# Will this change to a Trainium2 kernel pass its check?

The kernel runs 4 model parts in a row (aimv2, gmlpb, mamba370, rnnt) on the 8 cores of one Trainium2 chip. It is written with Tile and Bass and kept as a source tree under src/, which a build step joins into one file. The check builds it, runs it in the instruction-level simulator with the race detector on, and compares the outputs with a reference. The source before the change passes.

## The change

~~~diff
--- a/src/aimv2/back.py
+++ b/src/aimv2/back.py
@@ -7,7 +7,7 @@
 def project(env, before=()):
     w, mix, xo, ones, cols = env["a.wo"], env["a.mixr"], env["a.xoT"], env["c.ones"], env["a.cols"]
     x1 = env.keep("a.x1", [128, K, OWN], F32)
-    h2 = env.keep("a.h2", [128, K, OWN], BF16)
+    h2 = env.kept["a.h2"] = [env.tile("a.h2", [128, OWN], BF16) for _ in range(K)]
     rstd = env.tile("a.rstd", [128, OWN], F32)
     sqs = [env.tile("a.sq", [128, OWN], BF16) for _ in range(3)]
     g = env["a.vec"]["g_m"]
@@ -15,7 +15,7 @@
         for step in before:
             step(sec)
         cw, cmix, cxo, cones, crstd = sec.cell(w), sec.cell(mix), sec.cell(xo), sec.cell(ones), sec.cell(rstd)
-        cx1, csq, ch2 = [sec.part(x1) for _ in range(K)], [sec.cell(t) for t in sqs], [sec.part(h2) for _ in range(K)]
+        cx1, csq = sec.parts(x1, K), [sec.cell(t) for t in sqs]
         banks = [(env.banks[b], sec.bank(env.banks[b])) for b in range(4, 8)]
         ss, css = banks[3][0][:, 0:OWN], banks[3][1]
         def total(j):
@@ -33,50 +33,52 @@
         sec.do("act", [], [crstd], "activation", out=rstd[:], in_=rstd[:], func=ACT.Exp, scale=-0.5)
         sec.eng["act"].preload_act_table(ACT.Silu)
         for j in range(K):
-            sec.do("dve", [cx1[j], crstd, sec.cell(cols)], [ch2[j]], "scalar_tensor_tensor", out=h2[:, j, :], in0=x1[:, j, :], scalar=g[:, j : j + 1], in1=rstd[:], op0=ALU.mult, op1=ALU.mult)
+            sec.do("dve", [cx1[j], crstd, sec.cell(cols)], [sec.cell(h2[j])], "scalar_tensor_tensor", out=h2[j][:], in0=x1[:, j, :], scalar=g[:, j : j + 1], in1=rstd[:], op0=ALU.mult, op1=ALU.mult)
 def hidden(env, chunks, first, last, filler):
     h2 = env["a.h2"]
     hid = env.keep("a.hid", [128, HID, OWN], BF16) if first == 0 else env["a.hid"]
     acts = [env.tile("a.silu", [128, OWN], F32) for _ in range(3)]
     wide = WIDE
     with Section(env, f"ffn{first}", ("pe", "act", "dve")) as sec:
-        ch2, chid, cact = sec.cell(h2), [sec.part(hid) for _ in range(HID)], [sec.cell(t) for t in acts]
+        ch2, chid, cact = [sec.cell(t) for t in h2], sec.parts(hid, HID), [sec.cell(t) for t in acts]
         banks = [(env.banks[b], sec.bank(env.banks[b])) for b in range(6)]
         for m in range(first, last):
             pair, at = chunks[m * 128 // wide], m * 128 % wide
             cpair = [sec.cell(t) for t in pair]
             for n in range(2):
                 ps, cps = banks[2 * (m % 3) + n]
-                sec.pe([cpair[n], ch2], [cps], product(ps[:, 0:OWN], [(pair[n][:, k, at : at + 128], h2[:, k, :]) for k in range(K)]))
+                calls = product(ps[:, 0:OWN], [(pair[n][:, k, at : at + 128], h2[k][:]) for k in range(K)])
+                if m == 0 and n == 0:
+                    for k, call in enumerate(calls):
+                        sec.pe([cpair[n], ch2[k]], [cps], [call])
+                else:
+                    sec.pe([cpair[n], *ch2], [cps], calls)
             (gate, cgate), (up, cup) = banks[2 * (m % 3)], banks[2 * (m % 3) + 1]
             sec.do("act", [cgate], [cact[m % 3]], "activation", out=acts[m % 3][:], in_=gate[:, 0:OWN], func=ACT.Silu)
             sec.do("dve", [cup, cact[m % 3]], [chid[m]], "tensor_tensor", out=hid[:, m, :], in0=up[:, 0:OWN], in1=acts[m % 3][:], op=ALU.mult)
             for step in filler.take(4):
                 step(sec)
 def down(env, first, last):
-    hid, ws, x1, ident = env["a.hid"], env["a.wdown"], env["a.x1"], env["c.ident"]
+    hid, ws, x1 = env["a.hid"], env["a.wdown"], env["a.x1"]
     if first == 0:
-        env.keep("a.yT", [128, K, OWN], BF16)
-        env.keep("a.yAB", [AB, DIM], BF16)
-        env.keep("a.yC", [OWN - AB, DIM], BF16)
-    y, rows = env["a.yT"], (env["a.yAB"], env["a.yC"])
-    with Section(env, f"down{first}", ("pe", "act", "dve")) as sec:
-        chid, cx1, cid = sec.cell(hid), sec.cell(x1), sec.cell(ident)
+        env.kept["a.yT"] = [env.tile("a.yT", [128, OWN], BF16) for _ in range(K)]
+    with Section(env, f"down{first}", ("pe", "dve")) as sec:
         cws = [(w, lo, hi, sec.cell(w)) for w, lo, hi in ws]
-        cy, crows = [sec.part(y) for _ in range(K)], [sec.cell(r) for r in rows]
-        banks = [(env.banks[b], sec.bank(env.banks[b])) for b in range(8)]
         for j in range(first, last):
-            ps, cps = banks[6 + j % 2]
+            ps, cps, y = env.banks[6 + j % 2], sec.bank(env.banks[6 + j % 2]), env["a.yT"][j]
             calls = product(ps[:, 0:OWN], [(w[:, k, 128 * j : 128 * (j + 1)], hid[:, lo + k, :]) for w, lo, hi, _ in cws for k in range(hi - lo)])
-            sec.pe([chid, *(c for *_, c in cws)], [cps], calls)
-            sec.do("dve", [cps, cx1], [cy[j]], "tensor_tensor", out=y[:, j, :], in0=ps[:, 0:OWN], in1=x1[:, j, :], op=ALU.add)
-        for n, (lo, hi) in enumerate(HEAD):
-            ps, cps = banks[n]
-            tr = ps[0 : hi - lo].bitcast(BF16)[:, 0 : 128 * (last - first)].rearrange("p (j d) -> p j d", d=128)
-            sec.pe([cid, *cy[first:last]], [cps], flips([tr[:, j - first, :] for j in range(first, last)], [y[:, j, lo:hi] for j in range(first, last)], ident[:]))
-            out = rows[n][:, 128 * first : 128 * last].rearrange("p (j d) -> p j d", d=128)
-            if n == 0:
-                sec.do("dve", [cps], [crows[n]], "tensor_copy", out=out, in_=tr)
-            else:
-                sec.do("act", [cps], [crows[n]], "copy", out=out, in_=tr)
+            sec.pe([sec.cell(hid), *(c for *_, c in cws)], [cps], calls)
+            sec.do("dve", [cps, sec.cell(x1)], [sec.cell(y)], "tensor_tensor", out=y[:], in0=ps[:, 0:OWN], in1=x1[:, j, :], op=ALU.add)
+def rows(env, which, first, last, bank):
+    (lo, hi), key, ident, ys = HEAD[which], ("a.yAB", "a.yC")[which], env["c.ident"], env["a.yT"]
+    out = env[key] if key in env.kept else env.keep(key, [hi - lo, DIM], BF16)
+    with Section(env, f"rows{which}{first}", ("pe", "act", "dve")) as sec:
+        ps, cps = env.banks[bank], sec.bank(env.banks[bank])
+        tr = ps[0 : hi - lo].bitcast(BF16)[:, 0 : 128 * (last - first)].rearrange("p (j d) -> p j d", d=128)
+        sec.pe([sec.cell(ident), *(sec.cell(y) for y in ys[first:last])], [cps], flips([tr[:, j - first, :] for j in range(first, last)], [y[:, lo:hi] for y in ys[first:last]], ident[:]))
+        dest = out[:, 128 * first : 128 * last].rearrange("p (j d) -> p j d", d=128)
+        if which == 0 and first == 0:
+            sec.do("dve", [cps], [sec.cell(out)], "tensor_copy", out=dest, in_=tr)
+        else:
+            sec.do("act", [cps], [sec.cell(out)], "copy", out=dest, in_=tr)
 
--- a/src/aimv2/plan.py
+++ b/src/aimv2/plan.py
@@ -2,9 +2,9 @@
 from src.aimv2.weights import CHUNKS, DOWN, WIDE
 from src.common.arena import Bank, Buf
 from src.common.tokens import OWN
-DOWN_FIRST = ("a.attend", "a.wo", "a.f2", "a.f2")
+DOWN_FIRST = ("a.attend", "a.f0", "a.f0", "a.f2")
 LAST = ("a.f0", "a.f1", "a.f1", "a.f2", "a.f3", "a.f3")
-EARLY = 3
+FIRST = ("a.embed", "a.embed", "a.embed", "a.attend", "a.attend", "a.f0")
 BUFS = [
     Buf("a.x", 2048, "a.embed", "a.embed", bufs=10),
     Buf("a.xn", 2048, "a.embed", "a.embed", bufs=3),
@@ -29,12 +29,12 @@
     Buf("a.x1", K * OWN * 4, "a.wo", "a.emit"),
     Buf("a.sq", OWN * 2, "a.wo", "a.wo", bufs=3),
     Buf("a.rstd", OWN * 4, "a.wo", "a.wo"),
-    Buf("a.h2", K * OWN * 2, "a.wo", "a.f3"),
+    Buf("a.h2", OWN * 2, "a.wo", "a.f3", bufs=K),
     Buf("a.silu", OWN * 4, "a.f0", "a.f3", bufs=3),
     Buf("a.hid", HID * OWN * 2, "a.f0", "a.emit"),
-    Buf("a.yT", K * OWN * 2, "a.down", "g.out"),
-    Buf("a.yAB", 2048, "a.down", "g.out"),
-    Buf("a.yC", 2048, "a.down", "g.out"),
+    Buf("a.yT", OWN * 2, "a.down", "g.out", bufs=K),
+    Buf("a.yAB", 2048, "a.down", "m.out"),
+    Buf("a.yC", 2048, "a.down", "m.out"),
     Buf("a.ga", K * 2, "a.embed", "a.embed"),
     Buf("a.cols", K * 4, "a.embed", "a.wo"),
     Buf("a.cols.raw", 256, "a.embed", "a.wo"),
@@ -42,7 +42,7 @@
 for _c in range(CHUNKS):
     _wide = min(WIDE, HID * 128 - WIDE * _c)
     for _n in ("gate", "up"):
-        BUFS.append(Buf(f"a.w{_n}{_c}", K * _wide * 2, "a.embed" if _c < EARLY else "a.attend", LAST[_c]))
+        BUFS.append(Buf(f"a.w{_n}{_c}", K * _wide * 2, FIRST[_c], LAST[_c]))
 for _n in range(DOWN):
     BUFS.append(Buf(f"a.wdown{_n}", -(-HID // DOWN) * 2048, DOWN_FIRST[_n], "a.emit"))
 BANKS = [
--- a/src/gmlpb/inner.py
+++ b/src/gmlpb/inner.py
@@ -14,29 +14,30 @@
         stats, row = env.tile("g.stat", [OWN, 1, 6], F32), env.tile("g.row", [OWN, 4], F32)
         sec.do("dve", [sec.cell(x)], [sec.cell(stats)], "bn_stats", out=stats[:, 0, :], in_=x[:, 0:512])
         layer_norm_steps(env, sec, n[:], sec.cell(n), x[:, 0:512], sec.cell(x), stats, row)
-def side(env):
-    n, vec, bias, w, ident, ones = env["g.n"], env["g.vec"], env["g.bias"], env["g.wside"], env["c.ident"], env["c.ones"]
+def flip(env):
+    n, vec, bias, ident, ones = env["g.n"], env["g.vec"], env["g.bias"], env["c.ident"], env["c.ones"]
     h = env.keep("g.h", [128, K, OWN], BF16)
-    raw = env.tile("g.side", [OWN, HALF], BF16)
-    sent = env.keep("g.sent", [OWN, HALF], BF16)
-    with Section(env, "gside", ("pe", "act", "dve", "pool")) as sec:
-        banks = [(env.banks[b], sec.bank(env.banks[b])) for b in range(4)]
-        cvec, cbias, cones, ch = sec.cell(env["g.cols"]), sec.cell(bias), sec.cell(ones), [sec.part(h) for _ in range(K)]
-        chunks = HALF // FREE
-        for c in range(chunks):
-            ps, bank = banks[c]
-            sec.pe([cones, cbias], [bank], [("matmul", (ps[0:OWN, :],), dict(lhsT=ones[0:1, 0:OWN], rhs=bias[:, HALF + FREE * c : HALF + FREE * (c + 1)], start=True, stop=False))])
-        ps, bank = banks[3]
+    with Section(env, "gflip", ("pe", "dve")) as sec:
+        ps, bank = env.banks[4], sec.bank(env.banks[4])
         tr = ps[:].bitcast(BF16)[:, 0 : K * OWN].rearrange("p (k t) -> p k t", k=K)
         sec.pe([sec.cell(n), sec.cell(ident)], [bank], flips([tr[:, k, :] for k in range(K)], [n[:, 128 * k : 128 * (k + 1)] for k in range(K)], ident[0:OWN, 0:OWN]))
         for k in range(K):
             g, b = vec["g"][:, k : k + 1], vec["b"][:, k : k + 1]
-            sec.do("dve", [bank, cvec], [ch[k]], "tensor_scalar", out=h[:, k, :], in0=tr[:, k, :], scalar1=g, scalar2=b, op0=ALU.mult, op1=ALU.add)
+            sec.do("dve", [bank, sec.cell(env["g.cols"])], [sec.part(h)], "tensor_scalar", out=h[:, k, :], in0=tr[:, k, :], scalar1=g, scalar2=b, op0=ALU.mult, op1=ALU.add)
+        for c in range(HALF // FREE):
+            ps, bank = env.banks[c], sec.bank(env.banks[c])
+            sec.pe([sec.cell(ones), sec.cell(bias)], [bank], [("matmul", (ps[0:OWN, :],), dict(lhsT=ones[0:1, 0:OWN], rhs=bias[:, HALF + FREE * c : HALF + FREE * (c + 1)], start=True, stop=False))])
+def side(env):
+    w, h = env["g.wside"], env["g.h"]
+    raw = env.tile("g.side", [OWN, HALF], BF16)
+    sent = env.keep("g.sent", [OWN, HALF], BF16)
+    chunks = HALF // FREE
+    with Section(env, "gside", ("pe", "act", "dve", "pool")) as sec:
         stats, row = env.tile("g.stat", [OWN, chunks, 6], F32), env.tile("g.row", [OWN, 4], F32)
-        craw, cstats = [sec.part(raw) for _ in range(chunks)], sec.cell(stats)
+        craw, cstats = sec.parts(raw, chunks), sec.cell(stats)
         for c in range(chunks):
-            ps, bank = banks[c]
-            sec.pe([*ch, sec.cell(w)], [bank], [("matmul", (ps[0:OWN, :],), dict(lhsT=h[:, k, :], rhs=w[:, k, FREE * c : FREE * (c + 1)], start=False, stop=k == K - 1)) for k in range(K)])
+            ps, bank = env.banks[c], sec.bank(env.banks[c])
+            sec.pe([sec.cell(h), sec.cell(w)], [bank], [("matmul", (ps[0:OWN, :],), dict(lhsT=h[:, k, :], rhs=w[:, k, FREE * c : FREE * (c + 1)], start=False, stop=k == K - 1)) for k in range(K)])
             sec.do("act", [bank], [craw[c]], "activation", out=raw[:, FREE * c : FREE * (c + 1)], in_=ps[0:OWN, :], func=ACT.Gelu_apprx_tanh)
             sec.do("dve", [craw[c]], [cstats], "bn_stats", out=stats[:, c, :], in_=raw[:, FREE * c : FREE * (c + 1)])
         layer_norm_steps(env, sec, sent[:], sec.cell(sent), raw[:], craw, stats, row)
--- a/src/gmlpb/outer.py
+++ b/src/gmlpb/outer.py
@@ -37,7 +37,7 @@
                 ks = range(U // 2 * n, U // 2 * (n + 1))
                 sec.pe([halves[n], cell(w)], [bank], [("matmul", (ps[:, 0:OWN],), dict(lhsT=w[:, k, 128 * j : 128 * (j + 1)], rhs=prod[:, k, :], start=False, stop=k == U - 1)) for k in ks])
                 if n:
-                    sec.do("dve", [bank, cell(x)], [sec.part(y)], "tensor_tensor", out=y[:, j, :], in0=ps[:, 0:OWN], in1=x[:, j, 0:OWN], op=ALU.add)
+                    sec.do("dve", [bank, cell(x[j])], [sec.part(y)], "tensor_tensor", out=y[:, j, :], in0=ps[:, 0:OWN], in1=x[j][:, 0:OWN], op=ALU.add)
 def rows(env):
     y, ident = env["g.yT"], env["c.ident"]
     out = env.keep("g.y", [OWN, DIM], BF16)
--- a/src/gmlpb/plan.py
+++ b/src/gmlpb/plan.py
@@ -9,8 +9,8 @@
     Buf("g.cols.raw", 256, "a.embed", "a.f0"),
     Buf("g.fcols", 4 * 4, "a.embed", "g.out"),
     Buf("g.fcols.raw", 192, "a.embed", "a.f0"),
-    Buf("g.praw", 8 * TOKENS * 2, "a.embed", "a.attend"),
-    Buf("g.perm", TOKENS * 2, "a.embed", "a.wo", bufs=8),
+    Buf("g.praw", 6 * TOKENS * 2, "a.embed", "a.attend"),
+    Buf("g.perm", TOKENS * 2, "a.embed", "a.wo", bufs=6),
     Buf("g.wpos", 8 * TOKENS * 2, "a.wo", "g.pos"),
     Buf("g.bpos", TOKENS * 2, "a.embed", "g.in"),
     Buf("g.bpos0", TOKENS * 2, "a.embed", "a.attend"),
@@ -27,6 +27,6 @@
     Buf("g.back", HALF * 2, "g.in", "g.out"),
     Buf("g.prod", HALF * 2, "g.out", "g.out"),
     Buf("g.yT", K * OWN * 2, "g.out", "r.rec"),
-    Buf("g.y", DIM * 2, "g.out", "m.proj"),
+    Buf("g.y", DIM * 2, "m.in", "m.out"),
 ]
 
--- a/src/gmlpb/weights.py
+++ b/src/gmlpb/weights.py
@@ -21,34 +21,31 @@
     nc.sync.dma_start(out=w[:], in_=ins["gmlpb_w_out0"][:].rearrange("(k p) m -> p k m", p=OWN))
 def load_positions(env):
     nc, w, b = env.nc, env.ins["gmlpb_w_pos0"], env.ins["gmlpb_b_pos0"]
-    rows = nc.dram_tensor("g_wpos", [8, OWN, TOKENS], BF16)
-    nc.sync.dma_start(out=rows[:, 0 : tokens.GRID].rearrange("s (i j) d -> s i j d", i=tokens.STEPS), in_=tokens.grid(w))
-    for name in ("tail", "b"):
-        _, at, n = tokens.RUNS[name]
-        nc.sync.dma_start(out=rows[:, at : at + n], in_=tokens.run(w, name))
+    tiles = TOKENS // 128
+    raw = env.tile("g.praw", [128, tiles, TOKENS], BF16)
+    nc.sync.dma_start(out=raw[:], in_=w[:].rearrange("(a p) s -> p a s", p=128))
     plain, bpos = env.tile("g.bpos0", [OWN, TOKENS], BF16), env.keep("g.bpos", [OWN, 8, OWN], BF16)
     nc.sync.dma_start(out=plain[:], in_=b[:].rearrange("t d -> (t d)").partition_broadcast(OWN))
-    raw = env.tile("g.praw", [OWN, 8, TOKENS], BF16)
-    nc.sync.dma_start(out=raw[:], in_=rows[:].rearrange("s t d -> t s d"))
-    env.kept["g.perm"] = [env.tile("g.perm", [OWN, 8, OWN], BF16) for _ in range(8)]
+    env.kept["g.perm"] = [env.tile("g.perm", [128, 8, OWN], BF16) for _ in range(tiles)]
     def permute(sec, perm, src, cell):
         for o, i in tokens.spread(perm, src, 0, TOKENS):
-            sec.do("pool", [sec.cell(cell)], [sec.cell(perm)], "tensor_copy", out=o, in_=i)
-    steps = [lambda sec, r=r, perm=perm: permute(sec, perm, raw[:, r, :], raw) for r, perm in enumerate(env["g.perm"])]
+            sec.do("pool", [sec.cell(cell)], [sec.part(perm)], "tensor_copy", out=o, in_=i)
+    steps = [lambda sec, a=a, perm=perm: permute(sec, perm, raw[:, a, :], raw) for a, perm in enumerate(env["g.perm"])]
     return steps + [lambda sec: permute(sec, bpos, plain, plain)]
 def positions(env):
     w = env.keep("g.wpos", [OWN, 8, 8, OWN], BF16)
     shift = env.keep("g.shift", [OWN, FT, SPLIT, TOKENS // SPLIT], F32)
     ident, ones, cols = env["c.ident"], env["c.ones"], env["g.fcols"]
     flat = w[:].rearrange("p s r t -> p s (r t)")
-    def flip(sec, r):
-        perm, (ps, bank) = env["g.perm"][r], (env.banks[r % 4], sec.bank(env.banks[r % 4]))
-        tr = ps[0:OWN].bitcast(BF16)[:, 0 : 8 * OWN].rearrange("p (s t) -> p s t", s=8)
-        sec.pe([sec.cell(perm), sec.cell(ident)], [bank], flips([tr[:, s, :] for s in range(8)], [perm[:, s, :] for s in range(8)], ident[0:OWN, 0:OWN]))
-        if r % 2:
-            sec.do("dve", [bank], [sec.cell(w)], "tensor_copy", out=w[:, :, r, :], in_=tr)
-        else:
-            sec.do("act", [bank], [sec.cell(w)], "copy", out=w[:, :, r, :], in_=tr)
+    def flip(sec, s):
+        perms, (ps, bank) = env["g.perm"], (env.banks[s % 4], sec.bank(env.banks[s % 4]))
+        tr = ps[0:OWN].bitcast(BF16)[:, 0:TOKENS]
+        sec.pe([*(sec.cell(p) for p in perms), sec.cell(ident)], [bank], flips([tr[:, 128 * a : 128 * (a + 1)] for a in range(len(perms))], [p[:, s, :] for p in perms], ident[:]))
+        for n, (o, i) in enumerate(tokens.spread(w[:, s], tr, 0, TOKENS)):
+            if (s + (n > 0)) % 2:
+                sec.do("dve", [bank], [sec.part(w)], "tensor_copy", out=o, in_=i)
+            else:
+                sec.do("act", [bank], [sec.part(w)], "copy", out=o, in_=i)
     def sums(sec, n):
         ps, bank = env.banks[n], sec.bank(env.banks[n])
         width = TOKENS // SPLIT
--- a/src/mamba370/leave.py
+++ b/src/mamba370/leave.py
@@ -12,7 +12,7 @@
     t = env.tile("m.t", [128, KJ, OWN], F32)
     cols = ps[:, 0 : KJ * OWN].rearrange("p (j t) -> p j t", j=KJ)
     sec.do("dve", [sec.bank(ps), sec.cell(rstd)], [sec.cell(t)], "tensor_tensor", out=t[:], in0=cols, in1=rstd[:].unsqueeze(1).to_broadcast([128, KJ, OWN]), op=ALU.mult)
-    sec.do("dve", [sec.cell(t), sec.cell(x)], [sec.part(y)], "tensor_tensor", out=y[:, KJ * half : KJ * (half + 1), :], in0=t[:], in1=x[:, :, 0:OWN], op=ALU.add)
+    sec.do("dve", [sec.cell(t), sec.cell(x)], [sec.cell(y)], "tensor_tensor", out=y[:, KJ * half : KJ * (half + 1), :], in0=t[:], in1=x[:, :, 0:OWN], op=ALU.add)
 def project(env):
     got, ones = env["m.got"][:].rearrange("p r f t -> p (r f) t"), env["c.ones"]
     env.keep("m.yT", [128, NJ, OWN], BF16)
@@ -27,13 +27,11 @@
                 rstd_wide(env, sec, rstd, ps[:, 0:OWN], bank, INNER)
         add(env, sec, 0)
 def rest(env):
-    return [lambda sec, j=j: tile(env, sec, j) for j in range(KJ, NJ)] + [lambda sec: add(env, sec, 1)]
-def rows(env):
-    y, ident = env["m.yT"], env["c.ident"]
-    out = env.keep("m.y", [OWN, DIM], BF16)
-    with Section(env, "mrows", ("pe", "act")) as sec:
-        ps, bank = env.banks[3], sec.bank(env.banks[3])
-        tr = ps[0:OWN].bitcast(BF16).rearrange("p (j d) -> p j d", j=NJ)
-        sec.pe([sec.cell(y), sec.cell(ident)], [bank], flips([tr[:, j, :] for j in range(NJ)], [y[:, j, :] for j in range(NJ)], ident[:]))
-        sec.do("act", [bank], [sec.cell(out)], "copy", out=out[:].rearrange("p (j d) -> p j d", j=NJ), in_=tr)
+    y, ident, out = env["m.yT"], env["c.ident"], env.keep("m.y", [OWN, DIM], BF16)
+    def rows(sec, half):
+        ps, js = env.banks[1 + half], range(KJ * half, KJ * (half + 1))
+        tr = ps[0:OWN].bitcast(BF16)[:, 0 : 128 * KJ].rearrange("p (j d) -> p j d", j=KJ)
+        sec.pe([sec.cell(y), sec.cell(ident)], [sec.bank(ps)], flips([tr[:, j - js[0], :] for j in js], [y[:, j, :] for j in js], ident[:]))
+        sec.do("act", [sec.bank(ps)], [sec.part(out)], "copy", out=out[:, 128 * js[0] : 128 * (js[0] + KJ)].rearrange("p (j d) -> p j d", j=KJ), in_=tr)
+    return [lambda sec, j=j: tile(env, sec, j) for j in range(KJ, NJ)] + [lambda sec: add(env, sec, 1)] + [lambda sec, h=h: rows(sec, h) for h in range(2)]
 
--- a/src/mamba370/plan.py
+++ b/src/mamba370/plan.py
@@ -2,16 +2,16 @@
 from src.mamba370.config import DIM, KJ, KO, OWN, OWN_HEADS, PACK, T, TAPS, TOKENS, UT, VAL, VT
 UCOLS = UT * 128
 BUFS = [
-    Buf("m.wz", 2 * KJ * VAL * 2, "a.f2", "a.f3"),
-    Buf("m.wu", 2 * KJ * UCOLS * 2, "a.f2", "a.f3"),
-    Buf("m.wdt", 2 * KJ * OWN_HEADS * 2, "a.f2", "a.f3"),
-    Buf("m.wtmp", UCOLS * 4, "a.f2", "a.f3", bufs=2),
-    Buf("m.wze", KJ * VAL * 2, "a.f2", "m.proj"),
-    Buf("m.wue", KJ * UCOLS * 2, "a.f2", "m.proj"),
+    Buf("m.wz", 2 * KJ * VAL * 2, "a.f2", "g.pos"),
+    Buf("m.wu", 2 * KJ * UCOLS * 2, "a.f2", "g.pos"),
+    Buf("m.wdt", 2 * KJ * OWN_HEADS * 2, "a.f2", "g.pos"),
+    Buf("m.wtmp", UCOLS * 4, "a.f2", "g.pos", bufs=2),
+    Buf("m.wze", KJ * VAL * 2, "g.in", "m.proj"),
+    Buf("m.wue", KJ * UCOLS * 2, "g.in", "m.proj"),
     Buf("m.wdte", KJ * OWN_HEADS * 2, "a.f2", "m.proj"),
     Buf("m.wo", KO * DIM * 2, "g.in", "r.rec"),
     Buf("m.cols", 64 * 4, "a.f0", "m.out"),
-    Buf("m.cols.raw", 256, "a.f0", "a.f3"),
+    Buf("m.cols.raw", 256, "a.f0", "g.in"),
     Buf("m.conv", UT * TAPS * 256, "a.f2", "m.proj"),
     Buf("m.dskip", VT * 256, "g.in", "m.ssm"),
     Buf("m.dtb", 16, "a.f0", "m.proj"),
@@ -40,6 +40,6 @@
     Buf("m.rstd", OWN * 4, "m.out", "r.rec"),
     Buf("m.t", KJ * OWN * 4, "m.out", "r.rec", bufs=2),
     Buf("m.yT", DIM // 128 * OWN * 2, "m.out", "r.head"),
-    Buf("m.y", DIM * 2, "m.out", "r.head"),
+    Buf("m.y", DIM * 2, "r.rec", "r.head"),
 ]
 
--- a/src/rnnt/plan.py
+++ b/src/rnnt/plan.py
@@ -7,7 +7,7 @@
     Buf("r.wup", K * UP * 2, "g.pos", "r.head"),
     Buf("r.wdown", U * DIM * 2, "g.pos", "r.head"),
     Buf("r.bias", (GATES + UP + 2 * DIM) * 2, "g.in", "r.head"),
-    Buf("r.bup", UP * 2, "m.ssm", "r.head"),
+    Buf("r.bup", UP * 2, "m.in", "r.head"),
     Buf("r.shift", K * 2, "g.in", "r.rec"),
     Buf("r.cols", 16 * 4, "g.in", "r.head"),
     Buf("r.cols.raw", 256, "g.in", "m.ssm"),
--- a/src/schedule.py
+++ b/src/schedule.py
@@ -35,59 +35,66 @@
     aimv2_weights.qkv(env)
     embed.load(env, 3, 10)
     aimv2_weights.wo(env)
-    aimv2_weights.gate_up(env, 0, 1)
     permute = gmlpb_weights.load_positions(env)
+    aimv2_weights.gate_up(env, 0, 2)
     own = embed.own_rows(env)
     vectors = gmlpb_weights.vectors(env)
-    aimv2_weights.gate_up(env, 1, aimv2_plan.EARLY)
+    aimv2_weights.gate_up(env, 2, 3)
     heads = embed.exchange(env)
     front.run(env, Filler(permute))
-    aimv2_weights.gate_up(env, aimv2_plan.EARLY, aimv2_weights.CHUNKS)
-    aimv2_weights.down(env, 0, 2)
+    aimv2_weights.gate_up(env, 3, 5)
+    aimv2_weights.down(env, 0, 1)
     heads.send(env["a.mix"][:])
     env.whole_banks()
     flip, shift = gmlpb_weights.positions(env)
     back.project(env, [env["a.vec"].step] + own + flip)
     mamba_weights.vectors(env)
+    aimv2_weights.gate_up(env, 5, 6)
+    aimv2_weights.down(env, 1, 3)
     side = inner.exchange(env)
-    back.hidden(env, env["a.chunks"], 0, 12, Filler([env["m.vec"].step], vectors))
-    aimv2_weights.down(env, 2, 4)
+    back.hidden(env, env["a.chunks"], 0, 12, Filler(vectors))
+    aimv2_weights.down(env, 3, 4)
     mamba_weights.load(env)
-    back.hidden(env, env["a.chunks"], 12, 22, Filler(mamba_weights.fold(env)))
+    back.hidden(env, env["a.chunks"], 12, 22, Filler())
     gmlpb_weights.load(env)
     mamba_weights.load_out(env)
     states = rnnt_weights.vectors(env)
     rnnt_weights.load(env, ("w_in", "w_back"))
     back.down(env, 0, 4)
+    back.rows(env, 0, 0, 4, 0)
     inner.norm(env)
-    back.down(env, 4, 8)
+    back.down(env, 4, 6)
+    inner.flip(env)
+    back.down(env, 6, 8)
     inner.side(env)
     side.send(env["g.sent"][:].rearrange("p (s f) -> p s f", s=8))
     mixed = outer.exchange(env)
     inner.main_half(env)
-    run_steps(env, "late", shift + mamba_weights.late(env) + states)
+    run_steps(env, "late", shift + [env["m.vec"].step] + mamba_weights.late(env) + states)
     rnnt_weights.load(env, ("w_o", "w_mup", "w_mdown"))
     outer.mix(env)
     mixed.send(env["g.mixed"][:].rearrange("p r f t -> p r (f t)"))
     rows = enter.exchange(env)
+    run_steps(env, "fold", mamba_weights.fold(env))
+    back.rows(env, 0, 4, 8, 0)
+    back.rows(env, 1, 0, 8, 1)
     outer.project(env)
     enter.norm(env)
     rows.send(env["m.own"][:].rearrange("p k t -> p (k t)"))
-    emit.store(env)
     gated = mixer.exchange(env)
+    run_steps(env, "rfold", rnnt_weights.fold(env))
     outer.rows(env)
     project.run(env)
     mixer.run(env)
     gated.send(env["m.prod"][:].rearrange("p r f t -> p r (f t)"))
-    run_steps(env, "rfold", rnnt_weights.fold(env))
+    emit.store(env)
+    Store(env, 1, [(96, 512)]).send([(env["g.y"][:], 0, ("grid", "tail", "b"))])
     leave.project(env)
-    Store(env, 1, [(96, 512)]).send([(env["g.y"][:], 0, ("grid", "tail", "b"))])
     recur.run(env, Filler(leave.rest(env)))
+    Store(env, 2, [(64, 1024)]).send([(env["m.y"][:], 0, ("grid", "tail"))])
     y3 = Store(env, 3, [(60, 512)])
     rnnt_head.head(env)
     y3.send([(env["r.y"][:], 0, ("grid",))])
-    leave.rows(env)
-    Store(env, 2, [(64, 1024)]).send([(env["m.y"][:], 0, ("grid", "tail"))])
 def run_steps(env, name, steps):
     with Section(env, name, ("pe", "act", "dve", "pool")) as sec:
         for step in steps:
~~~

## Review

The diff moves buffer lifetimes in four plan files and reorders src/schedule.py. This first look asks how src/schedule.py, the file of the largest reordering, opens the run and what it calls around the changed lines, including the imports and the Filler and Store uses.

~~~text
$ cat -n src/schedule.py | sed -n '1,80p'
1	from contextlib import ExitStack
2	from src.aimv2 import back, embed, emit, front, plan as aimv2_plan, weights as aimv2_weights
3	from src.common import consts, norms
4	from src.common.arena import Arena, Buf
5	from src.common.env import Env
6	from src.common.filler import Filler
7	from src.common.section import Section
8	from src.common.store import Store
9	from src.gmlpb import inner, outer, plan as gmlpb_plan, weights as gmlpb_weights
10	from src.mamba370 import enter, leave, mixer, plan as mamba_plan, project, weights as mamba_weights
11	from src.rnnt import head as rnnt_head, plan as rnnt_plan, recur, weights as rnnt_weights
12	STAGES = """a.embed a.attend a.wo a.f0 a.f1 a.f2 a.f3 a.down a.emit g.in g.pos g.out m.in m.proj m.ssm m.out r.in r.rec r.head end""".split()
13	SHARED = [
14	    Buf("c.ident", 256, "a.embed", "end"),
15	    Buf("c.ones", 256, "a.embed", "end"),
16	    Buf("c.upper", 1024, "a.embed", "end"),
17	    Buf("c.minus_half", 4, "a.embed", "end"),
18	    Buf("c.eps", 4, "a.embed", "end"),
19	]
20	BUFS = SHARED + aimv2_plan.BUFS + gmlpb_plan.BUFS + mamba_plan.BUFS + rnnt_plan.BUFS
21	BANKS = aimv2_plan.BANKS
22	def run(tc, ins, outs):
23	    with ExitStack() as stack:
24	        env = Env(tc, ins, outs, Arena(tc, stack, STAGES, BUFS, BANKS))
25	        stack.enter_context(tc.manual_schedule())
26	        layers(env)
27	def layers(env):
28	    env.nc.scalar.preload_act_table_set("natural_log_exp_and_others")
29	    consts.identity(env)
30	    consts.ones(env)
31	    norms.constants(env)
32	    consts.upper(env, 512)
33	    embed.columns(env)
34	    embed.load(env, 0, 3)
35	    aimv2_weights.qkv(env)
36	    embed.load(env, 3, 10)
37	    aimv2_weights.wo(env)
38	    aimv2_weights.gate_up(env, 0, 1)
39	    permute = gmlpb_weights.load_positions(env)
40	    own = embed.own_rows(env)
41	    vectors = gmlpb_weights.vectors(env)
42	    aimv2_weights.gate_up(env, 1, aimv2_plan.EARLY)
43	    heads = embed.exchange(env)
44	    front.run(env, Filler(permute))
45	    aimv2_weights.gate_up(env, aimv2_plan.EARLY, aimv2_weights.CHUNKS)
46	    aimv2_weights.down(env, 0, 2)
47	    heads.send(env["a.mix"][:])
48	    env.whole_banks()
49	    flip, shift = gmlpb_weights.positions(env)
50	    back.project(env, [env["a.vec"].step] + own + flip)
51	    mamba_weights.vectors(env)
52	    side = inner.exchange(env)
53	    back.hidden(env, env["a.chunks"], 0, 12, Filler([env["m.vec"].step], vectors))
54	    aimv2_weights.down(env, 2, 4)
55	    mamba_weights.load(env)
56	    back.hidden(env, env["a.chunks"], 12, 22, Filler(mamba_weights.fold(env)))
57	    gmlpb_weights.load(env)
58	    mamba_weights.load_out(env)
59	    states = rnnt_weights.vectors(env)
60	    rnnt_weights.load(env, ("w_in", "w_back"))
61	    back.down(env, 0, 4)
62	    inner.norm(env)
63	    back.down(env, 4, 8)
64	    inner.side(env)
65	    side.send(env["g.sent"][:].rearrange("p (s f) -> p s f", s=8))
66	    mixed = outer.exchange(env)
67	    inner.main_half(env)
68	    run_steps(env, "late", shift + mamba_weights.late(env) + states)
69	    rnnt_weights.load(env, ("w_o", "w_mup", "w_mdown"))
70	    outer.mix(env)
71	    mixed.send(env["g.mixed"][:].rearrange("p r f t -> p r (f t)"))
72	    rows = enter.exchange(env)
73	    outer.project(env)
74	    enter.norm(env)
75	    rows.send(env["m.own"][:].rearrange("p k t -> p (k t)"))
76	    emit.store(env)
77	    gated = mixer.exchange(env)
78	    outer.rows(env)
79	    project.run(env)
80	    mixer.run(env)
~~~

src/schedule.py showed the stage list on line 12 and that all plan entries go to Arena on line 24. Hazard one is two live tiles on the same bytes. How does src/common/arena.py, imported on line 4, place a Buf with bufs above 1, and what orders reuse of bytes?

~~~text
$ cat -n src/common/arena.py | sed -n '1,80p'
1	from dataclasses import dataclass
2	SBUF_BYTES = 207 * 1024
3	BANK_BYTES = 2048
4	@dataclass(frozen=True)
5	class Buf:
6	    name: str
7	    bytes: int
8	    first: str
9	    last: str
10	    bufs: int = 1
11	    @property
12	    def size(self):
13	        return -(-self.bytes // 32) * 32 * self.bufs
14	@dataclass(frozen=True)
15	class Bank:
16	    name: str
17	    bank: int
18	    banks: int = 1
19	    bufs: int = 1
20	def fit(bufs, order):
21	    done = []
22	    for b in bufs:
23	        span = (order[b.first], order[b.last])
24	        assert span[0] <= span[1], b
25	        taken = sorted((o, o + d.size) for d, s, o in done if s[0] <= span[1] and span[0] <= s[1])
26	        at = 0
27	        for lo, hi in taken:
28	            if at + b.size <= lo:
29	                break
30	            at = max(at, hi)
31	        if at + b.size > SBUF_BYTES:
32	            return None, b
33	        done.append((b, span, at))
34	    return {b.name: (at, b) for b, _, at in done}, None
35	def place(bufs, order, tries=400):
36	    bufs = sorted(bufs, key=lambda b: (-b.size * (1 + order[b.last] - order[b.first]), b.name))
37	    for _ in range(tries):
38	        found, stuck = fit(bufs, order)
39	        if found:
40	            return found
41	        at = bufs.index(stuck)
42	        bufs.insert(at // 2, bufs.pop(at))
43	    raise AssertionError(f"no room for {stuck}")
44	class Arena:
45	    def __init__(self, tc, stack, stages, bufs, banks):
46	        order = {s: i for i, s in enumerate(stages)}
47	        self.at = place(bufs, order)
48	        self.banks = {b.name: b for b in banks}
49	        self.sb = stack.enter_context(tc.sbuf_pool(name="arena", bufs=1))
50	        self.ps = stack.enter_context(tc.psum_pool(name="banks", bufs=1))
51	    def tile(self, name, shape, dtype):
52	        at, b = self.at[name]
53	        size = dtype.size(dtype) if hasattr(dtype, "size") else 4
54	        for n in shape[1:]:
55	            size *= n
56	        assert size <= b.bytes, f"{name}: {size} > {b.bytes}"
57	        return self.sb.tile(list(shape), dtype, offset=at, bufs=b.bufs, tag=name, name=name.replace(".", "_"))
58	    def bank(self, name, shape, dtype):
59	        b = self.banks[name]
60	        return self.ps.tile(list(shape), dtype, offset=b.bank * BANK_BYTES, bufs=b.bufs, tag=name, name=name.replace(".", "_"),
61	                            padded_shape=None)
~~~

src/schedule.py showed the stage list and the old order of sends up to rows.send on line 75. The diff moves lifetimes by stage name in every plan. What are the start and end stages of the Bufs in src/mamba370/plan.py as they stand before the change?

~~~text
$ grep -rnE '^ +(Buf|Bank)\(|^        BUFS|BUFS.append|Bank\(' src/mamba370/plan.py
5:    Buf("m.wz", 2 * KJ * VAL * 2, "a.f2", "a.f3"),
6:    Buf("m.wu", 2 * KJ * UCOLS * 2, "a.f2", "a.f3"),
7:    Buf("m.wdt", 2 * KJ * OWN_HEADS * 2, "a.f2", "a.f3"),
8:    Buf("m.wtmp", UCOLS * 4, "a.f2", "a.f3", bufs=2),
9:    Buf("m.wze", KJ * VAL * 2, "a.f2", "m.proj"),
10:    Buf("m.wue", KJ * UCOLS * 2, "a.f2", "m.proj"),
11:    Buf("m.wdte", KJ * OWN_HEADS * 2, "a.f2", "m.proj"),
12:    Buf("m.wo", KO * DIM * 2, "g.in", "r.rec"),
13:    Buf("m.cols", 64 * 4, "a.f0", "m.out"),
14:    Buf("m.cols.raw", 256, "a.f0", "a.f3"),
15:    Buf("m.conv", UT * TAPS * 256, "a.f2", "m.proj"),
16:    Buf("m.dskip", VT * 256, "g.in", "m.ssm"),
17:    Buf("m.dtb", 16, "a.f0", "m.proj"),
18:    Buf("m.araw", 16, "a.f0", "g.pos"),
19:    Buf("m.a", 16, "g.in", "m.proj"),
20:    Buf("m.skipr", 16, "a.f0", "g.pos"),
21:    Buf("m.half", 256, "a.f0", "g.pos"),
22:    Buf("m.id32", 16, "a.f0", "m.proj"),
23:    Buf("m.sq0", KJ * OWN * 2, "m.in", "m.in"),
24:    Buf("m.rs", OWN * 4, "m.in", "m.in"),
25:    Buf("m.own", KJ * OWN * 2, "m.in", "m.proj"),
26:    Buf("m.h", 8 * KJ * OWN * 2, "g.out", "m.proj"),
27:    Buf("m.sg", VT * TOKENS * 2, "m.proj", "m.ssm"),
28:    Buf("m.upad", (TOKENS + TAPS) * 2, "m.proj", "m.proj", bufs=4),
29:    Buf("m.uc", UT * TOKENS * 2, "m.proj", "m.ssm"),
30:    Buf("m.dtT", TOKENS * 4, "m.proj", "m.proj"),
31:    Buf("m.dt", 6 * T * OWN_HEADS * 4, "m.proj", "m.ssm"),
32:    Buf("m.adt", T * OWN_HEADS * 2, "m.proj", "m.ssm"),
33:    Buf("m.vdt", T * VAL * 2, "m.ssm", "m.ssm"),
34:    Buf("m.cb", PACK * 2, "m.ssm", "m.ssm"),
35:    Buf("m.gap", TOKENS * 4, "m.proj", "m.ssm", bufs=2),
36:    Buf("m.fade", PACK * 2, "m.proj", "m.ssm", bufs=4),
37:    Buf("m.prod", 8 * VT * OWN * 2, "m.ssm", "m.out"),
38:    Buf("m.got", KO * OWN * 2, "m.proj", "r.rec"),
39:    Buf("m.sq", KO * OWN * 2, "m.out", "m.out"),
40:    Buf("m.rstd", OWN * 4, "m.out", "r.rec"),
41:    Buf("m.t", KJ * OWN * 4, "m.out", "r.rec", bufs=2),
42:    Buf("m.yT", DIM // 128 * OWN * 2, "m.out", "r.head"),
43:    Buf("m.y", DIM * 2, "m.out", "r.head"),
~~~

In src/common/arena.py, fit and place, lines 20 to 43, first order buffers by size times span and may reuse offsets where stage spans are disjoint. The mamba plan ends m.h at m.proj from g.out, whereas m.wz will end at g.pos. Which other buffers in src/ have spans from g.in to m.ssm, and what do the other plans hold?

~~~text
$ grep -rnE 'Buf\("[agr]\..*"(g\.(in|pos|out)|m\.|r\.|a\.(f3|down|emit))|Buf\(f' src
src/aimv2/plan.py:29:    Buf("a.x1", K * OWN * 4, "a.wo", "a.emit"),
src/aimv2/plan.py:32:    Buf("a.h2", K * OWN * 2, "a.wo", "a.f3"),
src/aimv2/plan.py:33:    Buf("a.silu", OWN * 4, "a.f0", "a.f3", bufs=3),
src/aimv2/plan.py:34:    Buf("a.hid", HID * OWN * 2, "a.f0", "a.emit"),
src/aimv2/plan.py:35:    Buf("a.yT", K * OWN * 2, "a.down", "g.out"),
src/aimv2/plan.py:36:    Buf("a.yAB", 2048, "a.down", "g.out"),
src/aimv2/plan.py:37:    Buf("a.yC", 2048, "a.down", "g.out"),
src/aimv2/plan.py:45:        BUFS.append(Buf(f"a.w{_n}{_c}", K * _wide * 2, "a.embed" if _c < EARLY else "a.attend", LAST[_c]))
src/aimv2/plan.py:47:    BUFS.append(Buf(f"a.wdown{_n}", -(-HID // DOWN) * 2048, DOWN_FIRST[_n], "a.emit"))
src/gmlpb/plan.py:4:    Buf("g.wside", K * HALF * 2, "a.f2", "g.in"),
src/gmlpb/plan.py:5:    Buf("g.wmain", K * HALF * 2, "a.f3", "g.in"),
src/gmlpb/plan.py:6:    Buf("g.wout", U * DIM * 2, "a.f3", "g.out"),
src/gmlpb/plan.py:7:    Buf("g.bias", (WIDE + DIM) * 2, "a.embed", "g.out"),
src/gmlpb/plan.py:8:    Buf("g.cols", 16 * 4, "a.embed", "g.out"),
src/gmlpb/plan.py:10:    Buf("g.fcols", 4 * 4, "a.embed", "g.out"),
src/gmlpb/plan.py:14:    Buf("g.wpos", 8 * TOKENS * 2, "a.wo", "g.pos"),
src/gmlpb/plan.py:15:    Buf("g.bpos", TOKENS * 2, "a.embed", "g.in"),
src/gmlpb/plan.py:17:    Buf("g.shift", FT * TOKENS * 4, "a.wo", "g.pos"),
src/gmlpb/plan.py:18:    Buf("g.stat", 3 * 6 * 4, "a.down", "g.in", bufs=2),
src/gmlpb/plan.py:19:    Buf("g.row", 16, "a.down", "g.in", bufs=2),
src/gmlpb/plan.py:20:    Buf("g.n", DIM * 2, "a.down", "g.in"),
src/gmlpb/plan.py:21:    Buf("g.h", K * OWN * 2, "a.down", "g.in"),
src/gmlpb/plan.py:22:    Buf("g.side", HALF * 2, "g.in", "g.in"),
src/gmlpb/plan.py:23:    Buf("g.sent", HALF * 2, "g.in", "g.in"),
src/gmlpb/plan.py:24:    Buf("g.got", HALF * 2, "a.f0", "g.pos"),
src/gmlpb/plan.py:25:    Buf("g.u", HALF * 2, "g.in", "g.out"),
src/gmlpb/plan.py:26:    Buf("g.mixed", HALF * 2, "g.pos", "g.out"),
src/gmlpb/plan.py:27:    Buf("g.back", HALF * 2, "g.in", "g.out"),
src/gmlpb/plan.py:28:    Buf("g.prod", HALF * 2, "g.out", "g.out"),
src/gmlpb/plan.py:29:    Buf("g.yT", K * OWN * 2, "g.out", "r.rec"),
src/gmlpb/plan.py:30:    Buf("g.y", DIM * 2, "g.out", "m.proj"),
src/rnnt/plan.py:4:    Buf("r.win", K * GATES * 2, "g.in", "r.in"),
src/rnnt/plan.py:5:    Buf("r.wback", K * GATES * 2, "g.in", "r.rec"),
src/rnnt/plan.py:6:    Buf("r.wo", K * DIM * 2, "g.pos", "r.head"),
src/rnnt/plan.py:7:    Buf("r.wup", K * UP * 2, "g.pos", "r.head"),
src/rnnt/plan.py:8:    Buf("r.wdown", U * DIM * 2, "g.pos", "r.head"),
src/rnnt/plan.py:9:    Buf("r.bias", (GATES + UP + 2 * DIM) * 2, "g.in", "r.head"),
src/rnnt/plan.py:10:    Buf("r.bup", UP * 2, "m.ssm", "r.head"),
src/rnnt/plan.py:11:    Buf("r.shift", K * 2, "g.in", "r.rec"),
src/rnnt/plan.py:12:    Buf("r.cols", 16 * 4, "g.in", "r.head"),
(56 lines in all)
~~~

The plans showed m.h beginning at g.out and g.yT, g.prod and g.y around it, while the diff ends m.wz, m.wu and m.wtmp at g.pos. The grep does not list the rest of rnnt. The diff runs mamba fold after enter.exchange. Does src/mamba370/enter.py allocate m.h in that exchange, and with which early writers?

~~~text
$ cat -n src/mamba370/enter.py | sed -n '1,60p'
1	from src.common.env import ACT, ALU, BF16, F32
2	from src.common.exchange import Exchange
3	from src.common.section import Section
4	from src.mamba370.config import HALF, KJ, OWN
5	def rstd_wide(env, sec, out, ss, css, size):
6	    eps = env["c.eps"]
7	    sec.do("act", [css, sec.cell(eps)], [sec.cell(out)], "activation", out=out[:], in_=ss, func=ACT.Ln, scale=1.0 / size, bias=eps[:, 0:1])
8	    sec.do("act", [], [sec.cell(out)], "activation", out=out[:], in_=out[:], func=ACT.Exp, scale=-0.5)
9	def exchange(env):
10	    h = env.keep("m.h", [128, 8, KJ * OWN], BF16)
11	    return Exchange(env, "rows", h[:], repeat="R p c -> S p R c")
12	def norm(env):
13	    y, ones = env["g.yT"], env["c.ones"]
14	    sq = env.tile("m.sq0", [128, KJ, OWN], BF16)
15	    rstd = env.tile("m.rs", [128, OWN], F32)
16	    own = env.keep("m.own", [128, KJ, OWN], BF16)
17	    with Section(env, "menter", ("pe", "act", "dve")) as sec:
18	        ps, bank = env.banks[0], sec.bank(env.banks[0])
19	        x = y[:, :, 0:OWN]
20	        sec.do("dve", [sec.cell(y)], [sec.cell(sq)], "tensor_tensor", out=sq[:], in0=x, in1=x, op=ALU.mult)
21	        sec.pe([sec.cell(sq), sec.cell(ones)], [bank], [("matmul", (ps[:, 0:OWN],), dict(lhsT=ones[:], rhs=sq[:, k, :], start=k == 0, stop=k == KJ - 1)) for k in range(KJ)])
22	        rstd_wide(env, sec, rstd, ps[:, 0:OWN], bank, HALF)
23	        sec.do("dve", [sec.cell(y), sec.cell(rstd)], [sec.cell(own)], "tensor_tensor", out=own[:], in0=x, in1=rstd[:].unsqueeze(1).to_broadcast([128, KJ, OWN]), op=ALU.mult)
~~~

The mamba plan starts m.h at g.out. Which lines of src/ allocate tiles with env.tile or env.keep in the rnnt folder, and in which functions, so that each can be set against its stage?

~~~text
$ grep -rnE '^def |env\.(tile|keep)\(|env\.kept' src/rnnt
src/rnnt/recur.py:8:        self.drive = env.tile("r.drive", [128, 2 * K, ROWS], BF16)
src/rnnt/recur.py:9:        self.driven = env.tile("r.driven", [128, K, ROWS], F32)
src/rnnt/recur.py:10:        self.trail = env.keep("r.trail", [128, K, ROWS], BF16)
src/rnnt/recur.py:11:        self.small = [env.tile("r.gate", [128, K, SEQS], F32) for _ in range(12)]
src/rnnt/recur.py:12:        self.state = [env.tile("r.state", [128, K, SEQS], F32) for _ in range(2)]
src/rnnt/recur.py:77:def run(env, filler):
src/rnnt/head.py:6:def bias_calls(ps, tiles, bias, at, ones):
src/rnnt/head.py:8:def sum_calls(ps, tiles, w, rhs, ks, last):
src/rnnt/head.py:10:def head(env):
src/rnnt/head.py:12:    x, c, xb, sq = env.tile("r.x", [128, K, ROWS], F32), env.tile("r.c", [128, K, ROWS], F32), env.tile("r.xb", [128, K, ROWS], BF16), env.tile("r.xb", [128, K, ROWS], BF16)
src/rnnt/head.py:13:    rstd, h, hid = env.tile("r.rstd", [128, ROWS], F32), env.tile("r.h", [128, K, ROWS], BF16), env.tile("r.hid", [128, U, ROWS], BF16)
src/rnnt/head.py:14:    y, out = env.tile("r.yT", [128, K, ROWS], BF16), env.keep("r.y", [ROWS, DIM], BF16)
src/rnnt/weights.py:6:def vectors(env):
src/rnnt/weights.py:8:    bias = env.keep("r.bias", [1, GATES + UP + 2 * DIM], BF16)
src/rnnt/weights.py:11:    vec = env.kept["r.vec"] = Columns(env, "r.cols", [(n, rows_of(ins["rnnt_" + n][:])) for n in ("g_m", "b_m")])
src/rnnt/weights.py:12:    h0 = env.tile("r.h0", [SEQS, DIM], BF16)
src/rnnt/weights.py:14:    start = env.keep("r.start", [128, K, SEQS], BF16)
src/rnnt/weights.py:21:def load(env, names):
src/rnnt/weights.py:25:        t = env.keep(key, [128, k, m], BF16)
src/rnnt/weights.py:27:def fold(env):
src/rnnt/weights.py:29:    out = env.keep("r.bup", [1, UP], BF16)
src/rnnt/weights.py:30:    shift = env.tile("r.shift", [128, K], BF16)
~~~

The diff defers mamba_weights.fold to a step after enter.exchange and late now carries the m.vec step. Which tiles do load, fold, late and vectors in src/mamba370/weights.py read and allocate, and at which point are raw tiles last read?

~~~text
$ cat -n src/mamba370/weights.py | sed -n '1,75p'
1	from concourse import bass
2	from src.common.env import ACT, ALU, BF16, F32
3	from src.common.vectors import Columns, rows_of
4	from src.mamba370.config import DIM, KJ, KO, OWN_HEADS, T, TAPS, UT, VAL, VT
5	FOLDED = (("m.wu", "m.wue", UT * 128), ("m.wz", "m.wze", VAL), ("m.wdt", "m.wdte", OWN_HEADS))
6	def tiles(ap):
7	    return ap.rearrange("(k p) m -> p k m", p=128)
8	def vectors(env):
9	    nc, ins, pid = env.nc, env.ins, env.pid
10	    taps = ins["mamba370_taps"]
11	    parts = [("g_a", rows_of(ins["mamba370_g_a"][:])), ("g_o", rows_of(ins["mamba370_g_o"][:]))]
12	    for j in range(TAPS):
13	        parts.append((f"val{j}", taps[j, bass.ds(pid * VAL, VAL)].rearrange("(n p) -> n p", p=128)))
14	        parts.append((f"pg{j}", taps[j, 2048:2304].rearrange("(n p) -> n p", p=128)))
15	    env.kept["m.vec"] = Columns(env, "m.cols", parts)
16	    raw = env.keep("m.dtb", [OWN_HEADS, 2], BF16)
17	    nc.sync.dma_start(out=raw[:, 0:1], in_=ins["mamba370_dt_bias"][:].unsqueeze(1))
18	    raw = env.keep("m.araw", [128, OWN_HEADS], BF16)
19	    nc.sync.dma_start(out=raw[:], in_=ins["mamba370_a_log"][:].partition_broadcast(128))
20	    raw = env.keep("m.skipr", [2, VT], BF16)
21	    nc.sync.dma_start(out=raw[:], in_=ins["mamba370_skip"][:].rearrange("(f h) -> h f", h=2))
22	    ident = env.keep("m.id32", [OWN_HEADS, OWN_HEADS], F32)
23	    nc.gpsimd.memset(ident[:], 0.0)
24	    nc.gpsimd.affine_select(out=ident[:], in_=ident[:], pattern=[[-1, OWN_HEADS]], compare_op=ALU.not_equal, fill=1.0, base=0, channel_multiplier=1)
25	    half = env.keep("m.half", [2, 128], BF16)
26	    nc.gpsimd.memset(half[:], 1.0)
27	    nc.gpsimd.affine_select(out=half[:], in_=half[:], pattern=[[1, 128]], compare_op=ALU.is_ge, fill=0.0, base=0, channel_multiplier=-64)
28	    nc.gpsimd.affine_select(out=half[:], in_=half[:], pattern=[[-1, 128]], compare_op=ALU.is_ge, fill=0.0, base=63, channel_multiplier=64)
29	def load(env):
30	    nc, ins, pid = env.nc, env.ins, env.pid
31	    wu = env.keep("m.wu", [128, 2 * KJ, UT * 128], BF16)
32	    nc.sync.dma_start(out=wu[:, :, 0:VAL], in_=tiles(ins["mamba370_w_u"][:, bass.ds(pid * VAL, VAL)]))
33	    nc.sync.dma_start(out=wu[:, :, VAL:], in_=tiles(ins["mamba370_w_u"][:, 2048:2304]))
34	    for key, name, n in (("m.wz", "w_z", VAL), ("m.wdt", "w_dt", OWN_HEADS)):
35	        w = env.keep(key, [128, 2 * KJ, n], BF16)
36	        nc.sync.dma_start(out=w[:], in_=tiles(ins["mamba370_" + name][:]))
37	    for _, dst, n in FOLDED:
38	        env.keep(dst, [128, KJ, n], BF16)
39	    env.keep("m.conv", [128, UT, TAPS, 128], BF16)
40	def load_out(env):
41	    wo = env.keep("m.wo", [128, KO, DIM], BF16)
42	    env.nc.sync.dma_start(out=wo[:], in_=tiles(env.ins["mamba370_w_o"][:]))
43	def fold(env):
44	    vec, table, ident = env["m.vec"], env["m.cols"], env["c.ident"]
45	    g, tmps = vec["g_a"], [env.tile("m.wtmp", [128, UT * 128], F32) for _ in range(2)]
46	    def add(sec, src, dst, n, j):
47	        w, out, whole = env[src], env[dst], tmps[j % 2]
48	        t = whole[:, 0:n]
49	        sec.do("dve", [sec.cell(w), sec.cell(table)], [sec.cell(whole)], "tensor_scalar", out=t, in0=w[:, KJ + j, :], scalar1=g[:, KJ + j : KJ + j + 1], scalar2=None, op0=ALU.mult)
50	        sec.do("dve", [sec.cell(w), sec.cell(whole)], [sec.part(out)], "scalar_tensor_tensor", out=out[:, j, :], in0=w[:, j, :], scalar=g[:, j : j + 1], in1=t, op0=ALU.mult, op1=ALU.add)
51	    def diagonal(sec, f, j):
52	        tap = vec[f"val{j}"][:, f : f + 1] if f < VT else vec[f"pg{j}"][:, f - VT : f - VT + 1]
53	        out = env["m.conv"]
54	        sec.do("dve", [sec.cell(ident), sec.cell(table)], [sec.part(out)], "tensor_scalar", out=out[:, f, j, :], in0=ident[:], scalar1=tap, scalar2=None, op0=ALU.mult)
55	    steps = [lambda sec, f=f, j=j: diagonal(sec, f, j) for f in range(UT) for j in range(TAPS)]
56	    return steps + [lambda sec, a=a, b=b, n=n, j=j: add(sec, a, b, n, j) for a, b, n in FOLDED for j in range(KJ)]
57	def late(env):
58	    out, skips = env.keep("m.a", [128, OWN_HEADS], F32), env.keep("m.dskip", [128, VT, 128], BF16)
59	    wo, raw, half, skip, ident, table = env["m.wo"], env["m.araw"], env["m.half"], env["m.skipr"], env["c.ident"], env["m.cols"]
60	    g = env["m.vec"]["g_o"]
61	    def small(sec):
62	        sec.do("act", [sec.cell(raw)], [sec.cell(out)], "activation", out=out[:], in_=raw[:], func=ACT.Exp)
63	        sec.do("dve", [], [sec.cell(out)], "tensor_scalar", out=out[:], in0=out[:], scalar1=-1.0, scalar2=None, op0=ALU.mult)
64	        ps, bank = env.banks[0], sec.bank(env.banks[0])
65	        sec.pe([sec.cell(half), sec.cell(skip)], [bank], [("matmul", (ps[:, 0:VT],), dict(lhsT=half[:], rhs=skip[:], start=True, stop=True))])
66	        for f in range(VT):
67	            sec.do("dve", [bank, sec.cell(ident)], [sec.cell(skips)], "tensor_scalar", out=skips[:, f, :], in0=ident[:], scalar1=ps[:, f : f + 1], scalar2=None, op0=ALU.mult)
68	    def gain(sec, k):
69	        sec.do("dve", [sec.cell(table)], [sec.part(wo)], "tensor_scalar", out=wo[:, k, :], in0=wo[:, k, :], scalar1=g[:, k : k + 1], scalar2=None, op0=ALU.mult)
70	    return [small] + [lambda sec, k=k: gain(sec, k) for k in range(KO)]
~~~

src/mamba370/weights.py lines 37 to 38 allocate m.wze and m.wue in load, before the back.hidden call with first 12 and last 22, although the changed plan starts them at g.in; enter.py line 10 allocates m.h before fold reads m.wz, planned to end at g.pos. The rnnt grep shows fold at weights.py line 27. What does lib/concourse/tile.py do when a tile is allocated over bytes whose old tile is used afterwards?

~~~text
$ grep -rnE 'def (tile|release|_release|manual_schedule|alloc|free)[a-z_]*\(|overlap|released|offset: |offset=' lib/concourse/tile.py
(library or docs, not printed)
~~~

enter.py and weights.py showed allocations in an order differing from the plan stages. Both go through env.keep and sec.cell. How does src/common/section.py, imported by schedule.py, make cells, parts and banks wait for earlier users, and when does a new tile wait for an overlapped old one?

~~~text
$ cat -n src/common/section.py | sed -n '1,80p'
1	ENGINES = {"pe": "tensor", "act": "scalar", "dve": "vector", "pool": "gpsimd", "sp": "sync"}
2	class Cell:
3	    def __init__(self, tile, bank=False):
4	        self.tile, self.bank = tile, bank
5	        self.wrote = None
6	        self.readers = {}
7	class Section:
8	    def __init__(self, env, name, engines):
9	        self.env, self.name = env, name
10	        self.eng = {e: getattr(env.nc, ENGINES[e]) for e in engines}
11	        self.sem = {e: env.tc.alloc_semaphore(f"{name}_{e}") for e in engines}
12	        self.count = dict.fromkeys(engines, 0)
13	        self.seen = {e: dict.fromkeys(engines, 0) for e in engines}
14	        self.cells, self.whole = [], {}
15	        self.done = {}
16	    def __enter__(self):
17	        self.guard = self.env.tc.tile_critical(name=self.name, done=self.done)
18	        self.guard.__enter__()
19	        return self
20	    def __exit__(self, *error):
21	        if error[0] is None:
22	            last = {}
23	            for c in self.cells:
24	                for e, n in (*c.readers.items(), *([c.wrote] if c.wrote else [])):
25	                    key = (id(c.tile), e)
26	                    last[key] = (max(n, last.get(key, (0, None))[0]), c.tile)
27	            for e in self.eng:
28	                self.done.setdefault((self.sem[e], self.count[e]), [])
29	            for (_, e), (n, tile) in last.items():
30	                self.done.setdefault((self.sem[e], n), []).append(tile)
31	        return self.guard.__exit__(*error)
32	    def part(self, tile):
33	        self.cells.append(Cell(tile))
34	        return self.cells[-1]
35	    def parts(self, tile, n):
36	        return [self.part(tile) for _ in range(n)]
37	    def cell(self, tile):
38	        return self._one(tile, False)
39	    def bank(self, tile):
40	        return self._one(tile, True)
41	    def bank_part(self, tile):
42	        self.cells.append(Cell(tile, bank=True))
43	        return self.cells[-1]
44	    def _one(self, tile, bank):
45	        if id(tile) not in self.whole:
46	            self.cells.append(Cell(tile, bank))
47	            self.whole[id(tile)] = self.cells[-1]
48	        return self.whole[id(tile)]
49	    def _wait(self, e, other, count):
50	        if self.seen[e][other] < count:
51	            self.eng[e].wait_ge(self.sem[other], count)
52	            self.seen[e][other] = count
53	    def _waits(self, e, reads, writes):
54	        need = {}
55	        for c in (*reads, *writes):
56	            if c.wrote and (c.wrote[0] != e or e != "pe"):
57	                need[c.wrote[0]] = max(need.get(c.wrote[0], 0), c.wrote[1])
58	        for c in (*writes, *(c for c in reads if c.bank)):
59	            for other, n in c.readers.items():
60	                if other != e:
61	                    need[other] = max(need.get(other, 0), n)
62	        for other, n in need.items():
63	            self._wait(e, other, n)
64	    def _note(self, e, reads, writes):
65	        self.count[e] += 1
66	        for c in reads:
67	            c.readers[e] = self.count[e]
68	        for c in writes:
69	            c.wrote, c.readers = (e, self.count[e]), {}
70	    def do(self, e, reads, writes, call, *more, **args):
71	        self._waits(e, reads, writes)
72	        ins = getattr(self.eng[e], call)(*more, **args)
73	        ins.then_inc(self.sem[e], 1)
74	        self._note(e, reads, writes)
75	        return ins
76	    def pe(self, reads, writes, calls):
77	        self._waits("pe", reads, writes)
78	        for call, more, args in calls:
79	            ins = getattr(self.eng["pe"], call)(*more, **args)
80	        ins.then_inc(self.sem["pe"], 1)
~~~

src/common/section.py lines 53 to 69 wait per cell inside a section and hand tiles to done at exit, lines 20 to 31; it does not show allocation waits. tile.py was left unread. The diff puts back.rows on banks 0 and 1 before outer.project, whose matmul uses start=False. Where in src/gmlpb/outer.py is that accumulation opened, and on which banks?

~~~text
$ cat -n src/gmlpb/outer.py | sed -n '1,52p'
1	from src.common.env import ACT, ALU, BF16, F32
2	from src.common.exchange import Exchange
3	from src.common.section import Section, flips, product
4	from src.gmlpb.config import DIM, FT, HALF, K, OWN, SPLIT, TOKENS, U, WIDE
5	def exchange(env):
6	    back = env.keep("g.back", [OWN, 8, FT * OWN], BF16)
7	    return Exchange(env, "mixed", back[:], rearrange="R p S c -> S p R c")
8	def mix(env):
9	    got, w, shift, cols = env["g.got"], env["g.wpos"][:].rearrange("p s r t -> p s (r t)"), env["g.shift"], env["g.fcols"]
10	    width = TOKENS // SPLIT
11	    out = env.keep("g.mixed", [OWN, 8, FT, OWN], BF16)
12	    with Section(env, "gmix", ("pe", "dve")) as sec:
13	        cell = sec.cell
14	        for n in range(SPLIT):
15	            for f in range(FT):
16	                ps, bank = env.banks[2 * n + f], sec.bank(env.banks[2 * n + f])
17	                sec.pe([cell(got), cell(env["g.wpos"])], [bank], product(ps[0:OWN, 0:width], [(got[:, s, OWN * f : OWN * (f + 1)], w[:, s, width * n : width * (n + 1)]) for s in range(8)]))
18	                split = lambda ap: ap.rearrange("p (r t) -> p r t", t=OWN)
19	                sec.do("dve", [bank, cell(cols), cell(shift)], [sec.part(out)], "scalar_tensor_tensor", out=out[:, 4 * n : 4 * (n + 1), f, :], in0=split(ps[0:OWN, 0:width]),
20	                       scalar=env["g.fvec"]["g"][:, f : f + 1], in1=split(shift[:, f, n, :]), op0=ALU.mult, op1=ALU.add)
21	def project(env):
22	    back, u, w, bias, ones, x = env["g.back"], env["g.u"], env["g.wout"], env["g.bias"], env["c.ones"], env["a.yT"]
23	    prod = env.tile("g.prod", [OWN, U, OWN], BF16)
24	    y = env.keep("g.yT", [128, K, OWN], BF16)
25	    with Section(env, "gout", ("pe", "act", "dve")) as sec:
26	        cell = sec.cell
27	        halves = [sec.part(prod), sec.part(prod)]
28	        banks = [(env.banks[4 + j], sec.bank(env.banks[4 + j])) for j in range(K)]
29	        for j, (ps, bank) in enumerate(banks):
30	            cols = slice(WIDE + 128 * j, WIDE + 128 * (j + 1))
31	            sec.pe([cell(bias), cell(ones)], [bank], [("matmul", (ps[:, 0:OWN],), dict(lhsT=bias[:, cols], rhs=ones[0:1, 0:OWN], start=True, stop=False))])
32	        for n in range(2):
33	            part = slice(U // 2 * n, U // 2 * (n + 1))
34	            sec.do("dve", [cell(back), cell(u)], [halves[n]], "tensor_tensor", out=prod[:, part, :], in0=back[:].rearrange("p r (f t) -> p (r f) t", f=FT)[:, part, :], in1=u[:, part, :], op=ALU.mult)
35	        for n in range(2):
36	            for j, (ps, bank) in enumerate(banks):
37	                ks = range(U // 2 * n, U // 2 * (n + 1))
38	                sec.pe([halves[n], cell(w)], [bank], [("matmul", (ps[:, 0:OWN],), dict(lhsT=w[:, k, 128 * j : 128 * (j + 1)], rhs=prod[:, k, :], start=False, stop=k == U - 1)) for k in ks])
39	                if n:
40	                    sec.do("dve", [bank, cell(x)], [sec.part(y)], "tensor_tensor", out=y[:, j, :], in0=ps[:, 0:OWN], in1=x[:, j, 0:OWN], op=ALU.add)
41	def rows(env):
42	    y, ident = env["g.yT"], env["c.ident"]
43	    out = env.keep("g.y", [OWN, DIM], BF16)
44	    with Section(env, "grows", ("pe", "act")) as sec:
45	        ps, bank = env.banks[3], sec.bank(env.banks[3])
46	        tr = ps[0:OWN].bitcast(BF16)[:, 0:DIM].rearrange("p (j d) -> p j d", j=K)
47	        sec.pe([sec.cell(y), sec.cell(ident)], [bank], flips([tr[:, j, :] for j in range(K)], [y[:, j, :] for j in range(K)], ident[:]))
48	        sec.do("act", [bank], [sec.cell(out)], "copy", out=out[:].rearrange("p (j d) -> p j d", j=K), in_=tr)
~~~

outer.py lines 28 to 38 open and close the accumulation inside one section, on banks 4 upwards, so back.rows on banks 0 and 1 does not break it. The diff adds transposes of m.yT on banks 1 and 2 to the steps given to recur.run. Which banks does src/rnnt/recur.py hold while it takes filler steps, and does it drain the filler?

~~~text
$ cat -n src/rnnt/recur.py | sed -n '1,80p'
1	from src.common.env import ACT, ALU, BF16, F32
2	from src.common.section import Section, product
3	from src.rnnt.config import G, K, ROWS, SEQS, STEPS
4	from src.rnnt.weights import BIAS
5	class Recur:
6	    def __init__(self, env):
7	        self.env, self.x = env, env["m.yT"]
8	        self.drive = env.tile("r.drive", [128, 2 * K, ROWS], BF16)
9	        self.driven = env.tile("r.driven", [128, K, ROWS], F32)
10	        self.trail = env.keep("r.trail", [128, K, ROWS], BF16)
11	        self.small = [env.tile("r.gate", [128, K, SEQS], F32) for _ in range(12)]
12	        self.state = [env.tile("r.state", [128, K, SEQS], F32) for _ in range(2)]
13	    def dense(self, part, b):
14	        sec, env = self.sec, self.env
15	        w, bias, ones, at = env["r.win"], env["r.bias"], env["c.ones"], BIAS["b_in"][0]
16	        ps, calls = env.banks[b], []
17	        for g in range(K):
18	            cols = slice(128 * (K * part + g), 128 * (K * part + g + 1))
19	            out = ps[:, ROWS * g : ROWS * (g + 1)]
20	            calls.append(("matmul", (out,), dict(lhsT=bias[:, at + cols.start : at + cols.stop], rhs=ones[0:1, 0:ROWS], start=True, stop=False)))
21	            calls += [("matmul", (out,), dict(lhsT=w[:, k, cols], rhs=self.x[:, k, 0:ROWS], start=False, stop=k == K - 1)) for k in range(K)]
22	        sec.pe([sec.cell(w), sec.cell(bias), sec.cell(ones), sec.cell(self.x)], [sec.bank(ps)], calls)
23	        return ps[:, 0 : K * ROWS].rearrange("p (g t) -> p g t", g=K)
24	    def drives(self):
25	        sec = self.sec
26	        for part, b in ((0, 5), (2, 6), (1, 7)):
27	            ps, bank = self.dense(part, b), sec.bank(self.env.banks[b])
28	            if part == 2:
29	                sec.do("dve", [bank], [sec.cell(self.driven)], "tensor_copy", out=self.driven[:], in_=ps)
30	            else:
31	                sec.do("act", [bank], [self.cdrive[part]], "copy", out=self.drive[:, K * part : K * (part + 1), :], in_=ps)
32	    def back(self, i, part, prev, cprev, ps, bank):
33	        sec, w, cols = self.sec, self.env["r.wback"], slice(SEQS * i, SEQS * (i + 1))
34	        out = ps[:, 0 : K * SEQS].rearrange("p (g t) -> p g t", g=K)
35	        if part < 2:
36	            ident = self.env["c.ident"]
37	            sec.pe([sec.cell(ident), self.cdrive[part]], [bank], [("matmul", (out,), dict(lhsT=ident[:], rhs=self.drive[:, K * part : K * (part + 1), cols], start=True, stop=False, skip_group_check=True))])
38	        calls = []
39	        for g in range(K):
40	            at = 128 * (K * part + g)
41	            calls += [("matmul", (out[:, g, :],), dict(lhsT=w[:, k, at : at + 128], rhs=prev[:, k, :], start=part == 2 and k == 0, stop=k == K - 1, skip_group_check=True)) for k in range(K)]
42	        sec.pe([sec.cell(w), cprev], [bank], calls)
43	        return out
44	    def step(self, i, prev, cprev, old, cold):
45	        sec, env, s = self.sec, self.env, i % 2
46	        r, z, n, keep, left, t = self.small[6 * s : 6 * s + 6]
47	        cell, cols = sec.cell, slice(SEQS * i, SEQS * (i + 1))
48	        psr, psn, psz = (env.banks[b] for b in ((0, 3, 4), (5, 6, 7))[s])
49	        outr = self.back(i, 0, prev, cprev, psr, sec.bank(psr))
50	        outn = self.back(i, 2, prev, cprev, psn, sec.bank(psn))
51	        outz = self.back(i, 1, prev, cprev, psz, sec.bank(psz))
52	        sec.do("act", [sec.bank(psr)], [cell(r)], "activation", out=r[:], in_=outr, func=ACT.Sigmoid)
53	        sec.do("dve", [cell(r), sec.bank(psn)], [cell(n)], "tensor_tensor", out=n[:], in0=outn, in1=r[:], op=ALU.mult)
54	        sec.do("dve", [cell(self.driven)], [cell(n)], "tensor_tensor", out=n[:], in0=n[:], in1=self.driven[:, :, cols], op=ALU.add)
55	        sec.do("act", [sec.bank(psz)], [cell(z)], "activation", out=z[:], in_=outz, func=ACT.Sigmoid)
56	        sec.do("act", [], [cell(n)], "activation", out=n[:], in_=n[:], func=ACT.Tanh)
57	        sec.do("dve", [cell(z)], [cell(left)], "tensor_scalar", out=left[:], in0=z[:], scalar1=-1.0, scalar2=1.0, op0=ALU.mult, op1=ALU.add)
58	        sec.do("dve", [cell(z), cold], [cell(keep)], "tensor_tensor", out=keep[:], in0=z[:], in1=old, op=ALU.mult)
59	        sec.do("dve", [cell(left), cell(n)], [cell(t)], "tensor_tensor", out=t[:], in0=left[:], in1=n[:], op=ALU.mult)
60	        sec.do("dve", [cell(t), cell(keep)], [self.ctrail[i]], "tensor_tensor", out=self.trail[:, :, cols], in0=t[:], in1=keep[:], op=ALU.add)
61	        new = self.state[s]
62	        sec.do("dve", [cell(t), cell(keep)], [cell(new)], "tensor_tensor", out=new[:], in0=t[:], in1=keep[:], op=ALU.add)
63	        return self.trail[:, :, cols], self.ctrail[i], new[:], cell(new)
64	    def emit(self, filler):
65	        env = self.env
66	        start = env["r.start"]
67	        with Section(env, "recur", ("pe", "act", "dve")) as self.sec:
68	            self.cdrive, self.ctrail = self.sec.parts(self.drive, 2), self.sec.parts(self.trail, STEPS)
69	            self.sec.eng["act"].preload_act_table(ACT.Sigmoid)
70	            self.drives()
71	            at = (start[:], self.sec.cell(start), start[:], self.sec.cell(start))
72	            for i in range(STEPS):
73	                at = self.step(i, *at)
74	                for step in filler.take(1):
75	                    step(self.sec)
76	            self.sec.eng["act"].preload_act_table_set("natural_log_exp_and_others")
77	def run(env, filler):
78	    Recur(env).emit(filler)
~~~

recur.py uses banks 0 and 3 to 7, lines 26 and 48, leaving banks 1 and 2; it takes one step per iteration on lines 72 to 75 and shows no drain after that loop. rest now returns two more steps. What are STEPS, KJ and NJ, how does Filler.take pick steps, and do EARLY references remain?

~~~text
$ grep -rnE 'STEPS.* = |SEQS.* = |EARLY|def take|class Filler|def __init__\(self, \*|K?[JN]J?.*, .* = [0-9]|KJ.* = |NJ = |^OWN.* = |\.take\(|pop\(|popleft|islice|banks\[(half|1 \+|1\]|2\])|min\(n,|self\.(steps|left|lists|queue)' src
src/aimv2/config.py:1:TOKENS, DIM, HEADS, HEAD, HIDDEN = 1280, 1024, 8, 128, 2816
src/aimv2/plan.py:7:EARLY = 3
src/aimv2/plan.py:45:        BUFS.append(Buf(f"a.w{_n}{_c}", K * _wide * 2, "a.embed" if _c < EARLY else "a.attend", LAST[_c]))
src/aimv2/attend.py:96:            for step in filler.take(1):
src/aimv2/back.py:54:            for step in filler.take(4):
src/schedule.py:42:    aimv2_weights.gate_up(env, 1, aimv2_plan.EARLY)
src/schedule.py:45:    aimv2_weights.gate_up(env, aimv2_plan.EARLY, aimv2_weights.CHUNKS)
src/common/tokens.py:2:STEPS, SEQS = 10, 6
src/common/tokens.py:6:OWN = A + B + C
src/common/filler.py:1:class Filler:
src/common/filler.py:2:    def __init__(self, *generators):
src/common/filler.py:4:    def take(self, n):
src/common/filler.py:8:        return self.take(len(self.todo))
src/common/arena.py:42:        bufs.insert(at // 2, bufs.pop(at))
src/gmlpb/config.py:1:TOKENS, DIM, WIDE, HALF = 768, 512, 3072, 1536
src/gmlpb/config.py:3:OWN = 96
src/mamba370/config.py:1:TOKENS, HALF, DIM = 512, 512, 1024
src/mamba370/config.py:3:OWN_HEADS = HEADS // 8
src/mamba370/config.py:8:KJ = HALF // 128
src/mamba370/config.py:12:OWN = 64
src/mamba370/project.py:72:            self.steps(*b[0])
src/mamba370/leave.py:5:NJ = DIM // 128
src/mamba370/leave.py:7:    wo, got, ps = env["m.wo"], env["m.got"][:].rearrange("p r f t -> p (r f) t"), env.banks[1 + j // KJ]
src/mamba370/leave.py:11:    rstd, x, y, ps = env["m.rstd"], env["g.yT"], env["m.yT"], env.banks[1 + half]
src/rnnt/recur.py:74:                for step in filler.take(1):
src/rnnt/config.py:2:STEPS, SEQS = 10, 6
src/build.py:27:        n = todo.pop()
~~~

The grep gave STEPS 10, KJ as HALF // 128 with HALF 512, hence 4, and NJ as 1024 // 128, hence 8; leave.py line 7 puts the second half on bank 2. Removed EARLY is used on schedule.py lines 42 and 45, both replaced. The body of Filler.take and references by other names were not shown. Does the check agree that the changed kernel passes?

## Verdict

1. The change moves mamba fold, rnnt fold, row transposes and stores, alters buffer spans, and builds g.wpos from six permuted tiles g.perm. 2. Fillers: recur.py lines 72 to 75 take one step in each of 10 iterations; rest returns 4 tiles, one add and two rows, 7 steps, so m.y is likely complete. 3. Banks: recur uses 0 and 3 to 7, rest uses 1 and 2. outer.py lines 28 to 38 open and close their accumulation in one section, so back.rows on 0 and 1 is harmless. inner.flip opens banks 0 to 2, while back.down(6, 8) uses 6 and 7. 4. r.bup was planned from m.ssm; weights.py line 29 in src/rnnt allocates it in fold, now before project.run. m.dtT lives at m.proj, so a start at m.ssm could have shared its bytes; the new start m.in makes arena.py line 25 keep them apart. 5. Open: m.wz, m.wu and m.wtmp end at g.pos, but fold runs after enter.exchange allocates m.h, planned from g.out; m.wze and m.wue start at g.in but are allocated earlier in load. Whether offsets overlap, and whether Exchange admits peers early, was not read. This is the weightiest risk; their use likely stays ordered. 6. Also open: the token permutation through tokens.spread, room in SBUF, and the waits of Store; each likely holds.

Forecast: passes.

## The check

~~~text
tile_stack_aimv2_gmlpb_mamba370_rnnt.py: 37 modules, 1710 lines
Relative error of output 0 in the simulator: 3.250e-03
Relative error of output 1 in the simulator: 5.164e-03
Relative error of output 2 in the simulator: 6.908e-03
Relative error of output 3 in the simulator: 8.142e-03
1 passed
~~~

## What the pass rests on

The check passed, with all four outputs in tolerance; it did not show whether any offsets overlap. The diff moves rnnt fold before project.run and starts r.bup at m.in instead of m.ssm. Which tiles and banks does fold in src/rnnt/weights.py use, and when is r.bup written?

~~~text
$ cat -n src/rnnt/weights.py | sed -n '20,50p'
20	    return [vec.step, step]
21	def load(env, names):
22	    shapes = {"w_in": ("r.win", K, GATES), "w_back": ("r.wback", K, GATES), "w_o": ("r.wo", K, DIM), "w_mup": ("r.wup", K, UP), "w_mdown": ("r.wdown", U, DIM)}
23	    for name in names:
24	        key, k, m = shapes[name]
25	        t = env.keep(key, [128, k, m], BF16)
26	        env.nc.sync.dma_start(out=t[:], in_=env.ins["rnnt_" + name][:].rearrange("(k p) m -> p k m", p=128))
27	def fold(env):
28	    w, bias, table, vec = env["r.wup"], env["r.bias"], env["r.cols"], env["r.vec"]
29	    out = env.keep("r.bup", [1, UP], BF16)
30	    shift = env.tile("r.shift", [128, K], BF16)
31	    at, _ = BIAS["b_mup"]
32	    def first(sec):
33	        sec.do("dve", [sec.cell(table)], [sec.cell(shift)], "tensor_copy", out=shift[:], in_=vec["b_m"])
34	    def row(sec, c):
35	        ps, cols = env.banks[5], slice(512 * c, 512 * (c + 1))
36	        sec.pe([sec.cell(shift), sec.cell(w)], [sec.bank(ps)], [("matmul", (ps[0:1, :],), dict(lhsT=shift[:, k : k + 1], rhs=w[:, k, cols], start=k == 0, stop=k == K - 1)) for k in range(K)])
37	        sec.do("dve", [sec.bank(ps), sec.cell(bias)], [sec.cell(out)], "tensor_tensor", out=out[:, cols], in0=ps[0:1, :], in1=bias[:, at + 512 * c : at + 512 * (c + 1)], op=ALU.add)
38	    def gain(sec, k):
39	        sec.do("dve", [sec.cell(table)], [sec.cell(w)], "tensor_scalar", out=w[:, k, :], in0=w[:, k, :], scalar1=vec["g_m"][:, k : k + 1], scalar2=None, op0=ALU.mult)
40	    return [first] + [lambda sec, c=c: row(sec, c) for c in range(UP // 512)] + [lambda sec, k=k: gain(sec, k) for k in range(K)]
~~~

r.bup is read later than its writing in fold, and m.dtT was planned at m.proj. At which lines of src/mamba370/project.py is m.dtT allocated, written and read, and which other tiles of stage m.proj are allocated there after the moved fold?

~~~text
$ cat -n src/mamba370/project.py | sed -n '1,80p'
1	from src.common import tokens
2	from src.common.env import ACT, ALU, BF16, F32
3	from src.common.section import Section, product
4	from src.mamba370.config import KJ, OWN, OWN_HEADS, T, TAPS, TOKENS, UT, VAL, VT
5	ORDER = (2, 3, 0, 1)
6	def natural(out, src):
7	    src = src.rearrange("p (r t) -> p r t", r=8)
8	    grid = src[:, :, 0 : tokens.GRID].rearrange("p s (i j) -> p s i j", i=tokens.STEPS)
9	    return [(out[:, 0:480].rearrange("p (i s j) -> p s i j", i=tokens.STEPS, s=8), grid),
10	            (out[:, 480:512].rearrange("p (s j) -> p s j", s=8), src[:, :, tokens.GRID :])]
11	class Project:
12	    def __init__(self, env):
13	        self.env, self.h = env, env["m.h"]
14	        self.uc = env.keep("m.uc", [128, UT, TOKENS], BF16)
15	        self.sg = env.keep("m.sg", [128, VT, 8, OWN], BF16)
16	        self.pads = {f: env.tile("m.upad", [128, TAPS - 1 + TOKENS], BF16) for f in ORDER}
17	        self.dtT = env.tile("m.dtT", [OWN_HEADS, TOKENS], F32)
18	        self.dt = env.keep("m.dt", [128, 6, T, OWN_HEADS], F32)
19	        self.adt = env.keep("m.adt", [128, T, OWN_HEADS], BF16)
20	    def columns(self, k):
21	        return self.h[:].rearrange("p r (k t) -> p r k t", k=KJ)[:, :, k, :]
22	    def product(self, ps, bank, w, cols):
23	        out = ps[0 : cols.stop - cols.start].rearrange("p (r t) -> p r t", r=8)
24	        self.sec.pe([self.ch, self.sec.cell(w)], [bank], product(out, [(w[:, k, cols], self.columns(k)) for k in range(KJ)]))
25	    def steps(self, ps, bank):
26	        sec, env = self.sec, self.env
27	        bias = env["m.dtb"]
28	        for cell, (out, src) in zip(self.cdtT, natural(self.dtT, ps[0:OWN_HEADS])):
29	            sec.do("dve", [bank, sec.cell(bias)], [cell], "tensor_scalar", out=out, in0=src, scalar1=bias[:, 0:1], scalar2=None, op0=ALU.add)
30	    def flip_steps(self, ps, bank):
31	        sec, env, dt = self.sec, self.env, self.dt
32	        c, ident = sec.cell(dt), env["m.id32"]
33	        out = ps[:, 0 : T * OWN_HEADS].rearrange("p (r h) -> p r h", r=T)
34	        sec.pe([*self.cdtT, sec.cell(ident)], [bank], [("transpose", (out[:, r, :], self.dtT[:, 128 * r : 128 * (r + 1)], ident[:]), {}) for r in range(T)])
35	        sec.do("dve", [bank], [c], "tensor_copy", out=dt[:, 0], in_=out)
36	        sec.do("dve", [], [c], "scalar_tensor_tensor", out=dt[:, 1], in0=dt[:, 0], scalar=-1.0, in1=dt[:, 0], op0=ALU.mult, op1=ALU.min)
37	        sec.do("act", [], [c], "activation", out=dt[:, 2], in_=dt[:, 1], func=ACT.Exp)
38	        sec.do("act", [], [c], "activation", out=dt[:, 2], in_=dt[:, 2], func=ACT.Ln, bias=1.0)
39	        sec.do("dve", [], [c], "scalar_tensor_tensor", out=dt[:, 3], in0=dt[:, 0], scalar=0.0, in1=dt[:, 2], op0=ALU.max, op1=ALU.add)
40	        a = env["m.a"]
41	        sec.do("dve", [c, sec.cell(a)], [sec.cell(self.adt)], "tensor_tensor", out=self.adt[:], in0=dt[:, 3], in1=a[:].unsqueeze(1).to_broadcast([128, T, OWN_HEADS]), op=ALU.mult)
42	    def running(self, ps, bank):
43	        sec, env, dt, adt = self.sec, self.env, self.dt, self.adt
44	        ones, upper = env["c.ones"], env["c.upper"]
45	        out = ps[:, 0 : T * OWN_HEADS].rearrange("p (r h) -> p r h", r=T)
46	        calls = []
47	        for r in range(T):
48	            calls += product(out[:, r, :], [(upper[:, 0:128] if k == r else ones[:], adt[:, k, :]) for k in range(r + 1)])
49	        sec.pe([sec.cell(adt), sec.cell(ones), sec.cell(upper)], [bank], calls)
50	        sec.do("dve", [bank], [sec.cell(dt)], "tensor_copy", out=dt[:, 4], in_=out)
51	        sec.do("dve", [], [sec.cell(dt)], "tensor_scalar", out=dt[:, 5], in0=dt[:, 4], scalar1=-1.0, scalar2=None, op0=ALU.mult)
52	    def keep(self, f, ps, bank):
53	        pad = self.pads[f]
54	        self.sec.do("pool", [], [self.cpad[f][2]], "memset", pad[:, 0 : TAPS - 1], 0.0)
55	        for cell, (out, src) in zip(self.cpad[f], natural(pad[:, TAPS - 1 :], ps)):
56	            self.sec.do("dve", [bank], [cell], "tensor_copy", out=out, in_=src)
57	    def convolve(self, f, ps, bank):
58	        sec, pad, diag = self.sec, self.pads[f], self.env["m.conv"]
59	        sec.pe([*self.cpad[f], sec.cell(diag)], [bank], product(ps[:], [(diag[:, f, j, :], pad[:, j : j + TOKENS]) for j in range(TAPS)]))
60	        sec.do("act", [bank], [self.cuc[f]], "activation", out=self.uc[:, f, :], in_=ps[:], func=ACT.Silu)
61	    def emit(self):
62	        env = self.env
63	        with Section(env, "mproj", ("pe", "act", "dve", "pool")) as self.sec:
64	            sec = self.sec
65	            self.ch = sec.cell(self.h)
66	            self.cuc = sec.parts(self.uc, UT)
67	            self.cdtT = sec.parts(self.dtT, 2)
68	            self.cpad = {f: sec.parts(pad, 3) for f, pad in self.pads.items()}
69	            b = [(p, sec.bank(p)) for p in env.banks]
70	            u = lambda f: self.product(*b[2 + ORDER.index(f)], env["m.wue"], slice(128 * f, 128 * (f + 1)))
71	            self.product(*b[0], env["m.wdte"], slice(0, OWN_HEADS))
72	            self.steps(*b[0])
73	            u(2)
74	            self.keep(2, *b[2])
75	            self.flip_steps(*b[1])
76	            sec.eng["act"].preload_act_table(ACT.Silu)
77	            u(3)
78	            self.keep(3, *b[3])
79	            self.running(*b[1])
80	            u(0)
~~~

The earlier lines of src/common/arena.py showed first-fit placement by size times span. The size of r.bup and its span decide what it may share. What are the full spans and sizes in src/rnnt/plan.py of the changed kernel, now that src/ holds it?

~~~text
$ cat -n src/rnnt/plan.py | sed -n '1,35p'
1	from src.common.arena import Buf
2	from src.rnnt.config import DIM, G, GATES, K, ROWS, SEQS, U, UP
3	BUFS = [
4	    Buf("r.win", K * GATES * 2, "g.in", "r.in"),
5	    Buf("r.wback", K * GATES * 2, "g.in", "r.rec"),
6	    Buf("r.wo", K * DIM * 2, "g.pos", "r.head"),
7	    Buf("r.wup", K * UP * 2, "g.pos", "r.head"),
8	    Buf("r.wdown", U * DIM * 2, "g.pos", "r.head"),
9	    Buf("r.bias", (GATES + UP + 2 * DIM) * 2, "g.in", "r.head"),
10	    Buf("r.bup", UP * 2, "m.in", "r.head"),
11	    Buf("r.shift", K * 2, "g.in", "r.rec"),
12	    Buf("r.cols", 16 * 4, "g.in", "r.head"),
13	    Buf("r.cols.raw", 256, "g.in", "m.ssm"),
14	    Buf("r.h0", DIM * 2, "g.in", "m.ssm"),
15	    Buf("r.start", K * SEQS * 2, "g.in", "r.rec"),
16	    Buf("r.state", K * SEQS * 4, "r.rec", "r.rec", bufs=2),
17	    Buf("r.drive", 2 * K * ROWS * 2, "r.in", "r.rec"),
18	    Buf("r.driven", K * ROWS * 4, "r.in", "r.rec"),
19	    Buf("r.gate", K * SEQS * 4, "r.rec", "r.rec", bufs=12),
20	    Buf("r.trail", K * ROWS * 2, "r.rec", "r.head"),
21	    Buf("r.x", K * ROWS * 4, "r.head", "r.head"),
22	    Buf("r.xb", K * ROWS * 2, "r.head", "r.head", bufs=2),
23	    Buf("r.c", K * ROWS * 4, "r.head", "r.head"),
24	    Buf("r.rstd", ROWS * 4, "r.head", "r.head"),
25	    Buf("r.h", K * ROWS * 2, "r.head", "r.head"),
26	    Buf("r.hid", U * ROWS * 2, "r.head", "r.head"),
27	    Buf("r.yT", K * ROWS * 2, "r.head", "r.head"),
28	    Buf("r.y", DIM * 2, "r.head", "end"),
29	]
~~~

fold uses bank 5 and writes r.bup on dve, line 37; project.py allocates m.dtT on line 17, written on line 29 and read on line 34. The plan starts r.bup at m.in. Does starting it at m.ssm let it share bytes with a tile that project.run allocates while r.bup awaits the head?

The first stage m.in of r.bup keeps Arena from giving it the bytes of tiles of stage m.proj alone, such as m.dtT and m.upad. The moved rnnt fold allocates and writes r.bup before project.run. With m.ssm as first stage, r.bup likely lands on m.dtT. Then m.dtT must wait until r.bup is released after its last reader, likely the rnnt head, while the head stands behind project.run. Tile's scheduler should find this cycle of tile slots and refuse the build with a deadlock.

~~~diff
--- a/src/rnnt/plan.py
+++ b/src/rnnt/plan.py
@@ -7,7 +7,7 @@
     Buf("r.wup", K * UP * 2, "g.pos", "r.head"),
     Buf("r.wdown", U * DIM * 2, "g.pos", "r.head"),
     Buf("r.bias", (GATES + UP + 2 * DIM) * 2, "g.in", "r.head"),
-    Buf("r.bup", UP * 2, "m.in", "r.head"),
+    Buf("r.bup", UP * 2, "m.ssm", "r.head"),
     Buf("r.shift", K * 2, "g.in", "r.rec"),
     Buf("r.cols", 16 * 4, "g.in", "r.head"),
     Buf("r.cols.raw", 256, "g.in", "m.ssm"),
~~~

Deadlock at the build: Tile's scheduler likely reports m_dtT or another tile of project.run waiting for the slot of r_bup, whose release depends on later instructions.

~~~text
tile_stack_aimv2_gmlpb_mamba370_rnnt.py: 37 modules, 1710 lines
E   concourse.bass_interp.DeadlockException: Deadlock detected!
E   Tile m_dtT_3103 (needed by I-7207, InstRemoteWaitInc from src/common/section.py:18) is waiting for a slot of tag 'm.dtT' of pool 'arena' (bufs=1); live tiles on the bytes of that tag's free slots: r_bup_3037.
E   If tiles on the same bytes must be live at the same time, give one of them other bytes, for example with offset= or a larger ring window.
Core 0 deadlocked waiting for tile slot m_dtT_3103 (space=SB, bytes=262144, tag=Some("m.dtT_arena_95")) in I-7207
(cores stuck: [0]; every core's waits and its program are in check.log)
1 failed
~~~

## Why

The change moves the rnnt fold in src/schedule.py ahead of project.run, so r.bup is allocated before m.dtT, which src/mamba370/project.py takes on line 17. In src/rnnt/plan.py it also starts r.bup at m.in instead of m.ssm. That span covers m.proj, the one stage of m.dtT, and fit in src/common/arena.py keeps buffers with a common stage apart. The changed kernel passed; with only m.ssm restored, the build stopped in a deadlock: m_dtT waited for a slot while r_bup was live on its bytes. The runs do not isolate the other edits, such as the spans of m.wz and m.wze. r.bup planned from m.ssm held with the fold after mixer.run and failed with it before project.run, where m.in held.

Read before the verdict: src/schedule.py:1-80, src/common/arena.py:1-80, src/mamba370/enter.py:1-60, src/mamba370/weights.py:1-75, src/common/section.py:1-80, src/gmlpb/outer.py:1-52, src/rnnt/recur.py:1-80.
